# Will this change to a Trainium2 kernel pass its check?

The kernel runs 3 model parts in a row (beit, qwen317, starcoder3) on the 8 cores of one Trainium2 chip. It is written with Tile and Bass and kept as a source tree under src/, which a build step joins into one file. The check builds it, runs it in the instruction-level simulator with the race detector on, and compares the outputs with a reference. The source before the change passes.

## The change

~~~diff
--- a/src/common/exchange.py
+++ b/src/common/exchange.py
@@ -15,13 +15,14 @@
         assert engines.bit_count() == ENGINES[rank], (arm, rank)
         for out, src in sends:
             k.nc.gpsimd.remote_dma(out(rank), src, k.sem[landed], k.sem["first_sent"], pid=first % CORES, routing_id=arm.pa.rid, dma_engine_mask=engines)
-def first_waits(k, engine, landed, count, sent=0):
+def first_waits(k, engine, landed, sent=0):
     for arm in engine.switch_core_id(n=128):
         rank = arm.logical % CORES
         if sent:
             engine.wait_ge(k.sem["first_sent"], sent * ENGINES[rank])
         if rank == 0:
-            engine.wait_ge(k.sem[landed], count * FIRST)
+            for name, count in landed.items():
+                engine.wait_ge(k.sem[name], count * FIRST)
         elif not sent:
             engine.nop()
 
--- a/src/main.py
+++ b/src/main.py
@@ -31,6 +31,11 @@
 LOCAL = [*stream.names(), *counts.SEMS, *consts.SEMS, *b_load.SEMS, *b_fold.SEMS, *b_ln1.SEMS, *b_attn.SEMS, *b_oproj.SEMS, *b_mlp.SEMS, *b_tail.SEMS,
          *q_load.SEMS, *q_qkv.SEMS, *q_attn.SEMS, *q_oproj.SEMS, *mlp.SEMS, *s_norm.SEMS, *s_mlp.SEMS]
 REMOTE = [*b_attn.REMOTE, *b_oproj.REMOTE, *b_mlp.REMOTE, *b_tail.REMOTE, *q_oproj.REMOTE, *mlp.REMOTE, *s_norm.REMOTE, *s_mlp.REMOTE]
+def store_last(k):
+    for a in range(2):
+        out = k.outs[2][a * 128 : (a + 1) * 128, :].rearrange("(r q) (j c) -> j q r c", q=16, j=8)
+        for j in range(8):
+            k.nc.sync.dma_start(out=out[j], in_=k.sb("y2_sb")[16 * j : 16 * j + 16, a, :, :])
 def tile_stack_beit_qwen317_starcoder3_kernel(tc, ins, outs):
     nc = tc.nc
     base = -(-nc.sbuf_base // 32) * 32
@@ -43,7 +48,6 @@
         k = Kit(tc, ins, outs, plan)
         k.y0_all = nc.dram_tensor("y0_all", [640, 1024], BF)
         k.y1_all = nc.dram_tensor("y1_all", [256, 2048], BF)
-        k.y2_all = nc.dram_tensor("y2_all", [256, 3072], BF)
         k.sem = sems.take(tc, LOCAL, REMOTE)
         used = [n for n in plan.tensors if n not in (*second.FIRST_USED, *third.FIRST_USED)]
         end1, end2, end3 = (k.sem[f"end{n}"] for n in (1, 2, 3))
@@ -60,14 +64,15 @@
             second.act(k)
             second.dve(k)
             second.pool(k)
-        nc.sync.dma_start(out=outs[1][:, :], in_=k.y1_all[:, :])
         with tc.If(rank == 0):
-            nc.sync.dma_start(out=outs[0][:, :], in_=k.y0_all[:, :])
-        with tc.tile_critical(name="last", done={(end3, 1): [*k.memory(third.USED), k.y2_all[:, :]]}):
+            nc.sync.dma_start(out=outs[0][:, :], in_=k.y0_all[:, :], max_dma_last_dim=1024)
+            nc.sync.dma_start(out=outs[1][:, :], in_=k.y1_all[:, :], max_dma_last_dim=1024)
+        with tc.tile_critical(name="last", done={(end3, 1): k.memory(third.USED)}):
             third.sp(k)
             third.pe(k)
             third.act(k)
             third.dve(k)
             third.pool(k)
-        nc.sync.dma_start(out=outs[2][:, :], in_=k.y2_all[:, :])
+        with tc.If(rank == 0):
+            store_last(k)
 
--- a/src/qwen/plan.py
+++ b/src/qwen/plan.py
@@ -17,7 +17,7 @@
     wide, _ = stack(ACTS, ("q_h_all", (128, 2, 8, 256), BF), ("q_h2_all", (128, 2, 8, 256), BF))
     turned = stack(ACTS + 8_192, ("q_hT0", (128, 16, 128), BF))[0] + stack(ACTS + 30_720, ("q_hT1", (128, 16, 128), BF))[0]
     part, _ = stack(ACTS + 30_720, ("q_part", (128, 2, 2048), BF))
-    acts, end = stack(ACTS + 40_960, ("q_x1T", (128, 2, 256), F32), ("q_h2T", (128, 2, 256), BF), ("q_y1T", (128, 2, 256), BF), ("q_y1", (128, 2, 256), BF),
+    acts, end = stack(ACTS + 40_960, ("q_x1T", (128, 2, 256), F32), ("q_h2T", (128, 2, 256), BF), ("q_y1T", (128, 2, 384), BF), ("q_y1", (128, 2, 256), BF),
                       *mlp.ROWS, ("r_sq", (128, 2, 256), F32), ("r_g", (128, 2, 384), F32), ("r_tok", (128, 2, 64), F32), ("r_rs", (128, 2, 16), F32),
                       ("s_mom", (128, 2, 48), F32), ("s_h", (128, 2, 384), BF))
     assert end <= ACTS + 58_880, end - ACTS
--- a/src/sections/second.py
+++ b/src/sections/second.py
@@ -7,7 +7,7 @@
 from src.star import mlp as s_mlp
 from src.star import norm as s_norm
 Q, S = q_mlp.M, s_mlp.M
-FIRST_USED = ("q_recv", "q_y1T", "q_y1", "m_hid", "m_silu", "s_mom", "s_t", "s_h", "s_h_all", "s_wup", "s_wdown", "s_bd", "s_res", "s_part", "s_recv")
+FIRST_USED = ("q_recv", "q_y1T", "q_y1", "m_hid", "m_silu", "s_mom", "s_t", "s_h", "s_h_all", "s_wup", "s_wdown", "s_bd", "s_res", "s_part", "s_recv", "s_xa", "s_xb", "s_xr")
 USED = (*FIRST_USED, "b_y0", "ident", "pick", "ones32", "twos32", "eps5", "eps6", "warm", "vecs2", "q_h2_all", "q_wgu", "q_wdown", "q_part", "q_x1T",
         "r_sq", "r_g", "r_tok", "r_rs")
 def pe(k):
@@ -59,11 +59,13 @@
     q_mlp.up_dve(k, 4)
     s_norm.moments_dve(k, 0)
     s_norm.norm_dve(k, 0)
+    s_norm.order_dve(k, 0)
     q_mlp.up_dve(k, 5)
     mlp.down_dve(k, Q, 1)
     s_norm.out_dve(k, 1)
     s_norm.moments_dve(k, 1)
     s_norm.norm_dve(k, 1)
+    s_norm.order_dve(k, 1)
     mlp.down_dve(k, S, 0)
 def pool(k):
     b_tail.rows_pool(k)
@@ -82,8 +84,6 @@
     for name, count in (("m_ed", 7), ("m_ea", 7), ("f_p", 6)):
         sp.wait_ge(k.sem[name], count)
     sp.nop().then_inc(k.sem["end2"], 1)
-    exchange.first_waits(k, sp, "y0_in", 5)
-    for name, count in (("y1_in", 64),):
-        sp.wait_ge(k.sem[name], count)
+    exchange.first_waits(k, sp, {"y0_in": 5, "y1_in": 2})
     sp.nop().then_inc(k.sem["end2"], 1)
 
--- a/src/sections/third.py
+++ b/src/sections/third.py
@@ -1,9 +1,9 @@
 from src.common import exchange, mlp
 from src.star import mlp as s_mlp
 S = s_mlp.M
-FIRST_USED = ("s_y2",)
-USED = ("spread", "vecs2", "m_hid", "s_h_all", "s_wup", "s_wdown", "s_part", "s_recv", "s_res", "s_y2")
-SENDS = {"a_sent": 5, "h_sent": 4, "d_sent": 5, "y_sent": 4, "p_sent": 6, "sent": 14}
+FIRST_USED = ("s_y2", "y2_sb")
+USED = ("spread", "vecs2", "m_hid", "s_h_all", "s_wup", "s_wdown", "s_part", "s_recv", "s_res", *FIRST_USED)
+SENDS = {"a_sent": 5, "h_sent": 4, "d_sent": 5, "y_sent": 4, "p_sent": 6, "sent": 4}
 def pe(k):
     s_mlp.up_pe(k, 3)
     s_mlp.up_pe(k, 4)
@@ -25,10 +25,8 @@
     s_mlp.rows_pool(k, 1)
 def sp(k):
     sp = k.nc.sync
-    for a in range(2):
-        sp.wait_ge(k.sem[f"y2_in{a}"], 48)
     for name, n in SENDS.items():
         sp.wait_ge(k.sem[name], n * exchange.SENT)
-    exchange.first_waits(k, sp, "y0_in", 5, sent=5)
+    exchange.first_waits(k, sp, {"y2_in": 2}, sent=9)
     sp.nop().then_inc(k.sem["end3"], 1)
 
--- a/src/star/load.py
+++ b/src/star/load.py
@@ -3,7 +3,7 @@
 from src.qwen.load import END as QWEN_END
 WUP = QWEN_END
 BDOWN = WUP + CHUNKS
-WDOWN = BDOWN + 3
+WDOWN = BDOWN + 1
 END = WDOWN + 2 * CHUNKS
 def loads(k):
     out = []
@@ -11,9 +11,8 @@
     for c in range(CHUNKS):
         at = slice(c * CHUNK, (c + 1) * CHUNK)
         out.append((k.sb("s_wup")[:, :, at], up[:, :, at], free))
-    bias = k.ins["starcoder3_b_down"][:].rearrange("(n j c) -> n j c", n=3, j=8)
-    for n in range(3):
-        out.append((k.sb("s_bd")[:, n, :], bias[n].unsqueeze(1).to_broadcast([8, 16, 128]), None))
+    bias = k.ins["starcoder3_b_down"][:].rearrange("(j c) -> j c", j=8)
+    out.append((k.sb("s_bd")[:], bias.unsqueeze(1).to_broadcast([8, 16, 384]), None))
     down = rows(k, "starcoder3_w_down")
     windows = (("m_u", 4), ("p_in0", 16)), (("m_u", 6), ("h3_in0", 16)), (("p_in1", 16),)
     for m in range(2 * CHUNKS):
--- a/src/star/mlp.py
+++ b/src/star/mlp.py
@@ -5,8 +5,8 @@
 from src.star import load
 from src.star.config import FT
 SEMS = ("z_b", "z_p", "z_y")
-REMOTE = ("y2_in0", "y2_in1")
-PLACES = 3
+REMOTE = ("y2_in",)
+BLOCK = 384
 class M:
     down, down_load, part, recv = "s_wdown", load.WDOWN, "s_part", "s_recv"
     unit, half, first, chunks, sent = 6, 2, 8, 6, 64
@@ -32,31 +32,23 @@
     op.then_inc(s["m_h"], 1)
 def bias_pool(k, a):
     nc, s = k.nc.gpsimd, k.sem
-    for n in range(PLACES):
-        stream.landed(k, nc, load.BDOWN + n)
-    nc.wait_ge(s["f_rows"], a + 1)
-    for n in range(PLACES):
-        y1 = k.sb("q_y1")[:, a, n % 2 * 128 : n % 2 * 128 + 128]
-        nc.tensor_tensor(k.sb("s_res")[:, a, n, :], y1, k.sb("s_bd")[:, n, :], ADD).then_inc(s["z_b"], 1)
+    stream.landed(k, nc, load.BDOWN)
+    nc.wait_ge(s["f_rows"], 2 * a + 2)
+    nc.tensor_tensor(k.sb("s_res")[:, a, :], k.sb("s_xr")[:, a, :], k.sb("s_bd")[:], ADD).then_inc(s["z_b"], 1)
 def sum_pe(k, a):
     nc, s, recv = k.nc.tensor, k.sem, k.sb("s_recv")[:, a, :]
     nc.wait_ge(s[f"p_in{2 + a}"], exchange.LANDED)
     nc.wait_ge(*((s["z_y"], 1) if a else (s["f_d"], 12)))
-    for n in range(PLACES):
-        for j in range(8):
-            sel = k.sb("spread")[:, 112 - 16 * j : 240 - 16 * j]
-            at = (8 * n + j) * 128
-            mm = nc.matmul(k.bank(3)[:, n * 128 : (n + 1) * 128], sel, recv[:, at : at + 128], start=j == 0, stop=j == 7)
+    for j in range(8):
+        sel = k.sb("spread")[:, 112 - 16 * j : 240 - 16 * j]
+        mm = nc.matmul(k.bank(3)[:, 0:BLOCK], sel, recv[:, j * BLOCK : (j + 1) * BLOCK], start=j == 0, stop=j == 7)
     mm.then_inc(s["z_p"], 1)
 def rows_dve(k, a):
     nc, s = k.nc.vector, k.sem
-    nc.wait_ge(s["z_b"], PLACES * (a + 1))
+    nc.wait_ge(s["z_b"], a + 1)
     nc.wait_ge(s["z_p"], a + 1)
-    ps = k.bank(3)[:, 0 : PLACES * 128].rearrange("p (n c) -> p n c", n=PLACES)
-    nc.tensor_tensor(k.sb("s_y2")[:, a, :, :], ps, k.sb("s_res")[:, a, :, :], ADD).then_inc(s["z_y"], 1)
+    nc.tensor_tensor(k.sb("s_y2")[:, a, :], k.bank(3)[:, 0:BLOCK], k.sb("s_res")[:, a, :], ADD).then_inc(s["z_y"], 1)
 def rows_pool(k, a):
     k.nc.gpsimd.wait_ge(k.sem["z_y"], a + 1)
-    for n in range(PLACES):
-        out = k.y2_all[a * 128 : (a + 1) * 128, n * 1024 : (n + 1) * 1024]
-        exchange.spread(k, out, k.sb("s_y2")[:, a, n, :], "R (j q) c -> S (R q) (j c)", f"y2_in{a}", "sent", q=16)
+    exchange.to_first(k, [(lambda rank: k.sb("y2_sb")[:, a, rank, :], k.sb("s_y2")[:, a, :])], "y2_in")
 
--- a/src/star/norm.py
+++ b/src/star/norm.py
@@ -3,15 +3,16 @@
 from src.common.counts import ROOT_STAR, STAT_STAR
 from src.common.kit import ACT, ADD, FREE, MUL, SUB
 from src.star.config import D, FT, WRAP
-SEMS = ("f_p", "f_d", "f_sq", "f_rows")
+SEMS = ("f_p", "f_d", "f_sq", "f_x", "f_rows")
 REMOTE = ("h3_in0", "h3_in1", "y1_in")
+ROWS, RES = 256, 384
 def sum_pe(k, a):
     nc, s = k.nc.tensor, k.sem
     nc.wait_ge(s[f"p_in{a}"], exchange.LANDED)
     nc.wait_ge(*((s["f_d"], 4) if a else (s["root"], ROOT_STAR)))
     rows.add_up(k, k.bank(3), k.sb("q_recv")[:, a, :], WRAP).then_inc(s["f_p"], 1)
 def out_dve(k, a):
-    nc, s, y1 = k.nc.vector, k.sem, k.sb("q_y1T")[:, a, :]
+    nc, s, y1 = k.nc.vector, k.sem, k.sb("q_y1T")[:, a, 0:256]
     nc.wait_ge(s["f_p"], 3 * a + 1)
     nc.tensor_tensor(y1, k.bank(3)[:, 0:256], k.sb("q_x1T")[:, a, :], ADD).then_inc(s["f_d"], 1)
     nc.wait_ge(s["f_d"], 8 * a + 1)
@@ -23,15 +24,21 @@
 def out_act(k, a):
     nc, s = k.nc.scalar, k.sem
     nc.wait_ge(s["f_d"], 8 * a + 1)
-    nc.activation(k.sb("r_sq")[:, a, :], k.sb("q_y1T")[:, a, :], ACT.Square).then_inc(s["f_sq"], 1)
+    nc.activation(k.sb("r_sq")[:, a, :], k.sb("q_y1T")[:, a, 0:256], ACT.Square).then_inc(s["f_sq"], 1)
+def order_dve(k, a):
+    nc, s, y1 = k.nc.vector, k.sem, k.sb("q_y1T")[:, a, :]
+    nc.tensor_copy(y1[:, 256:384], y1[:, 0:128]).then_inc(s["f_x"], 1)
+    if a:
+        nc.wait_ge(s["f_rows"], 2)
+    nc.tensor_copy(k.sb("s_xa")[:].rearrange("p (t j q) -> p t j q", t=2, q=16), y1[:, 0:256].rearrange("p (j t q) -> p t j q", t=2, q=16))
+    nc.wait_ge(s["f_x"], 2 * a + 1)
+    nc.tensor_copy(k.sb("s_xb")[:].rearrange("p (t j q) -> p t j q", t=3, q=16), y1.rearrange("p (j t q) -> p t j q", t=3, q=16)).then_inc(s["f_x"], 1)
 def rows_pe(k, a):
-    nc, s = k.nc.tensor, k.sem
-    nc.wait_ge(s["f_d"], 8 * a + 1)
-    if a:
-        nc.wait_ge(s["f_rows"], a)
-    for n in range(2):
-        at = slice(n * 128, (n + 1) * 128)
-        t = nc.transpose(k.bank_bf(2)[:, at], k.sb("q_y1T")[:, a, at], k.sb("ident")[:])
+    nc, s, ps = k.nc.tensor, k.sem, k.bank_bf(2)
+    nc.wait_ge(s["f_x"], 2 * a + 2)
+    for n in range(5):
+        src = k.sb("s_xa")[:, n * 128 : (n + 1) * 128] if n < 2 else k.sb("s_xb")[:, (n - 2) * 128 : (n - 1) * 128]
+        t = nc.transpose(ps[:, n * 128 : (n + 1) * 128], src, k.sb("ident")[:])
     t.then_inc(s["f_p"], 1)
 def total_pe(k, a):
     nc, s, tok = k.nc.tensor, k.sem, k.sb("r_tok")[:, a, :]
@@ -41,12 +48,13 @@
 def rows_act(k, a):
     nc, s = k.nc.scalar, k.sem
     nc.wait_ge(s["f_p"], 3 * a + 3)
-    nc.activation(k.sb("q_y1")[:, a, :], k.bank_bf(2)[:, 0:256], ACT.Copy).then_inc(s["f_rows"], 1)
+    nc.activation(k.sb("q_y1")[:, a, :], k.bank_bf(2)[:, 0:ROWS], ACT.Copy).then_inc(s["f_rows"], 1)
+    nc.activation(k.sb("s_xr")[:, a, :], k.bank_bf(2)[:, ROWS : ROWS + RES], ACT.Copy).then_inc(s["f_rows"], 1)
 def rows_pool(k, a):
-    k.nc.gpsimd.wait_ge(k.sem["f_rows"], a + 1)
-    for n in range(2):
-        out = k.y1_all[a * 128 : (a + 1) * 128, n * 1024 : (n + 1) * 1024]
-        exchange.spread(k, out, k.sb("q_y1")[:, a, n * 128 : (n + 1) * 128], "R (j q) c -> S (R q) (j c)", "y1_in", "sent", q=16)
+    k.nc.gpsimd.wait_ge(k.sem["f_rows"], 2 * a + 1)
+    def place(rank):
+        return k.y1_all[a * 128 + 16 * rank : a * 128 + 16 * rank + 16, :].rearrange("q (j c) -> j q c", j=8)
+    exchange.to_first(k, [(place, k.sb("q_y1")[:, a, :])], "y1_in")
 def moments_dve(k, a):
     nc, s, ps = k.nc.vector, k.sem, k.bank(3)
     mean, sq, var = (k.sb("s_mom")[:, a, n * 16 : (n + 1) * 16] for n in range(3))
@@ -61,7 +69,7 @@
     nc.wait_ge(s["f_d"], 8 * a + 4)
     nc.activation(k.sb("r_rs")[:, a, :], k.sb("s_mom")[:, a, 32:48], ACT.Sqrt, bias=k.sb("eps5")[:]).then_inc(s["root"], 1)
 def norm_dve(k, a):
-    nc, s, rs, y1 = k.nc.vector, k.sem, k.sb("r_rs")[:, a, :], k.sb("q_y1T")[:, a, :]
+    nc, s, rs, y1 = k.nc.vector, k.sem, k.sb("r_rs")[:, a, :], k.sb("q_y1T")[:, a, 0:256]
     t, g, h = k.sb("s_t")[:, a, :], k.sb("r_g")[:, a, :], k.sb("s_h")[:, a, :]
     nc.tensor_tensor(rows.tiles(t), rows.tiles(y1), rows.each_tile(k.sb("s_mom")[:, a, 0:16], WRAP), SUB).then_inc(s["f_d"], 1)
     nc.wait_ge(s["root"], ROOT_STAR + a + 1)
--- a/src/star/plan.py
+++ b/src/star/plan.py
@@ -2,12 +2,15 @@
 from src.common.kit import BF, F32
 from src.common.layout import ACTS, W1, W2
 def plan():
-    up, end = stack(W1, ("s_wup", (128, 24, 768), BF), ("s_bd", (128, 3, 128), BF), ("s_res", (128, 2, 3, 128), F32))
+    up, end = stack(W1, ("s_wup", (128, 24, 768), BF), ("s_bd", (128, 384), BF), ("s_res", (128, 2, 384), F32),
+                    ("s_xa", (128, 256), BF), ("s_xb", (128, 384), BF), ("s_xr", (128, 2, 384), BF))
     assert end <= W2
-    recv, end = stack(W2 + 8_192, ("s_recv", (128, 2, 3072), BF), ("s_y2", (128, 2, 3, 128), BF), ("s_t", (128, 2, 256), F32))
+    recv, end = stack(W2 + 8_192, ("s_recv", (128, 2, 3072), BF), ("s_y2", (128, 2, 384), BF), ("s_t", (128, 2, 256), F32))
     assert end <= W2 + 24_576
     down, _ = stack(W2 + 24_576, ("s_wdown", (128, 6, 3072), BF))
+    outs, end = stack(W2 + 73_728, ("y2_sb", (128, 2, 8, 384), BF))
+    assert end <= ACTS
     wide, end = stack(ACTS + 16_384, ("s_h_all", (128, 2, 8, 384), BF), ("s_part", (128, 2, 3072), BF))
     assert end == ACTS + 40_960
-    return up + recv + down + wide
+    return up + recv + down + outs + wide
 
~~~

## Review

The change moves the y1 and y2 outputs to core rank 0 through exchange.to_first and places new tiles s_xa, s_xb, s_xr and y2_sb. What do exchange.to_first, spread and first_waits do, and which counts do they raise?

~~~text
$ cat -n src/common/exchange.py | sed -n '1,80p'
1	from concourse.replica_groups import get_dma_mask_from_physical, logical_to_physical_core_id
2	from src.common.kit import CORES
3	LANDED, SENT = 16, 16
4	ENGINES = (16, 16, 16, 16, 8, 8, 8, 8)
5	FIRST = sum(ENGINES)
6	def spread(k, out, src, pattern, landed, sent, **sizes):
7	    k.nc.gpsimd.remote_dma_broadcast_einops(out, src, k.sem[landed], k.sem[sent], repeat=pattern, sizes=sizes or None)
8	def scatter(k, out, src, pattern, landed, sent, **sizes):
9	    k.nc.gpsimd.remote_dma_broadcast_einops(out, src, k.sem[landed], k.sem[sent], rearrange=pattern, sizes=sizes or None)
10	def to_first(k, sends, landed):
11	    for arm in k.nc.gpsimd.switch_core_id(n=128):
12	        rank = arm.logical % CORES
13	        first = logical_to_physical_core_id(arm.logical - rank, arm.node_id_4)
14	        engines = get_dma_mask_from_physical(arm.pa.phys, first)
15	        assert engines.bit_count() == ENGINES[rank], (arm, rank)
16	        for out, src in sends:
17	            k.nc.gpsimd.remote_dma(out(rank), src, k.sem[landed], k.sem["first_sent"], pid=first % CORES, routing_id=arm.pa.rid, dma_engine_mask=engines)
18	def first_waits(k, engine, landed, count, sent=0):
19	    for arm in engine.switch_core_id(n=128):
20	        rank = arm.logical % CORES
21	        if sent:
22	            engine.wait_ge(k.sem["first_sent"], sent * ENGINES[rank])
23	        if rank == 0:
24	            engine.wait_ge(k.sem[landed], count * FIRST)
25	        elif not sent:
26	            engine.nop()
~~~

Lines 10 to 17 show that to_first hands landed and first_sent to remote_dma; line 22 waits for first_sent in units of ENGINES[rank], line 24 for landed in units of FIRST, the sum of ENGINES (line 5). The diff waits sent=9 and y1_in, y2_in of 2. The new order_dve and rows_pe in src/star/norm.py copy q_y1T into s_xa and s_xb ahead of five transposes. What order of operations, waits and counts stands in src/star/norm.py before the change?

~~~text
$ cat -n src/star/norm.py | sed -n '1,80p'
1	from src.common import exchange, rows
2	from src.common.consts import column
3	from src.common.counts import ROOT_STAR, STAT_STAR
4	from src.common.kit import ACT, ADD, FREE, MUL, SUB
5	from src.star.config import D, FT, WRAP
6	SEMS = ("f_p", "f_d", "f_sq", "f_rows")
7	REMOTE = ("h3_in0", "h3_in1", "y1_in")
8	def sum_pe(k, a):
9	    nc, s = k.nc.tensor, k.sem
10	    nc.wait_ge(s[f"p_in{a}"], exchange.LANDED)
11	    nc.wait_ge(*((s["f_d"], 4) if a else (s["root"], ROOT_STAR)))
12	    rows.add_up(k, k.bank(3), k.sb("q_recv")[:, a, :], WRAP).then_inc(s["f_p"], 1)
13	def out_dve(k, a):
14	    nc, s, y1 = k.nc.vector, k.sem, k.sb("q_y1T")[:, a, :]
15	    nc.wait_ge(s["f_p"], 3 * a + 1)
16	    nc.tensor_tensor(y1, k.bank(3)[:, 0:256], k.sb("q_x1T")[:, a, :], ADD).then_inc(s["f_d"], 1)
17	    nc.wait_ge(s["f_d"], 8 * a + 1)
18	    tok = k.sb("r_tok")[:, a, :].rearrange("p (h s q) -> p s h q", h=2, q=16)
19	    halves = y1.rearrange("p (h n q) -> p h q n", h=2, q=16)
20	    nc.tensor_reduce(tok[:, 0, :, :], halves, axis=FREE, op=ADD)
21	    nc.wait_ge(s["f_sq"], a + 1)
22	    nc.tensor_reduce(tok[:, 1, :, :], k.sb("r_sq")[:, a, :].rearrange("p (h n q) -> p h q n", h=2, q=16), axis=FREE, op=ADD).then_inc(s["stat"], 1)
23	def out_act(k, a):
24	    nc, s = k.nc.scalar, k.sem
25	    nc.wait_ge(s["f_d"], 8 * a + 1)
26	    nc.activation(k.sb("r_sq")[:, a, :], k.sb("q_y1T")[:, a, :], ACT.Square).then_inc(s["f_sq"], 1)
27	def rows_pe(k, a):
28	    nc, s = k.nc.tensor, k.sem
29	    nc.wait_ge(s["f_d"], 8 * a + 1)
30	    if a:
31	        nc.wait_ge(s["f_rows"], a)
32	    for n in range(2):
33	        at = slice(n * 128, (n + 1) * 128)
34	        t = nc.transpose(k.bank_bf(2)[:, at], k.sb("q_y1T")[:, a, at], k.sb("ident")[:])
35	    t.then_inc(s["f_p"], 1)
36	def total_pe(k, a):
37	    nc, s, tok = k.nc.tensor, k.sem, k.sb("r_tok")[:, a, :]
38	    nc.wait_ge(s["stat"], STAT_STAR + a + 1)
39	    nc.matmul(k.bank(3)[:, 256:288], k.sb("twos32")[:].to_broadcast([128, 128]), tok[:, 0:32], start=True, stop=False)
40	    nc.matmul(k.bank(3)[:, 256:288], k.sb("ones32")[:].to_broadcast([128, 128]), tok[:, 32:64], start=False, stop=True).then_inc(s["f_p"], 1)
41	def rows_act(k, a):
42	    nc, s = k.nc.scalar, k.sem
43	    nc.wait_ge(s["f_p"], 3 * a + 3)
44	    nc.activation(k.sb("q_y1")[:, a, :], k.bank_bf(2)[:, 0:256], ACT.Copy).then_inc(s["f_rows"], 1)
45	def rows_pool(k, a):
46	    k.nc.gpsimd.wait_ge(k.sem["f_rows"], a + 1)
47	    for n in range(2):
48	        out = k.y1_all[a * 128 : (a + 1) * 128, n * 1024 : (n + 1) * 1024]
49	        exchange.spread(k, out, k.sb("q_y1")[:, a, n * 128 : (n + 1) * 128], "R (j q) c -> S (R q) (j c)", "y1_in", "sent", q=16)
50	def moments_dve(k, a):
51	    nc, s, ps = k.nc.vector, k.sem, k.bank(3)
52	    mean, sq, var = (k.sb("s_mom")[:, a, n * 16 : (n + 1) * 16] for n in range(3))
53	    nc.wait_ge(s["f_p"], 3 * a + 2)
54	    nc.tensor_scalar(mean, ps[:, 256:272], 1.0 / D, 0.0, MUL, ADD).then_inc(s["f_d"], 1)
55	    nc.wait_ge(s["f_d"], 8 * a + 2)
56	    nc.tensor_tensor(sq, mean, mean, MUL).then_inc(s["f_d"], 1)
57	    nc.wait_ge(s["f_d"], 8 * a + 3)
58	    nc.scalar_tensor_tensor(var, ps[:, 272:288], 1.0 / D, sq, MUL, SUB).then_inc(s["f_d"], 1)
59	def root_act(k, a):
60	    nc, s = k.nc.scalar, k.sem
61	    nc.wait_ge(s["f_d"], 8 * a + 4)
62	    nc.activation(k.sb("r_rs")[:, a, :], k.sb("s_mom")[:, a, 32:48], ACT.Sqrt, bias=k.sb("eps5")[:]).then_inc(s["root"], 1)
63	def norm_dve(k, a):
64	    nc, s, rs, y1 = k.nc.vector, k.sem, k.sb("r_rs")[:, a, :], k.sb("q_y1T")[:, a, :]
65	    t, g, h = k.sb("s_t")[:, a, :], k.sb("r_g")[:, a, :], k.sb("s_h")[:, a, :]
66	    nc.tensor_tensor(rows.tiles(t), rows.tiles(y1), rows.each_tile(k.sb("s_mom")[:, a, 0:16], WRAP), SUB).then_inc(s["f_d"], 1)
67	    nc.wait_ge(s["root"], ROOT_STAR + a + 1)
68	    nc.reciprocal(rs, rs).then_inc(s["flip"], 1)
69	    nc.wait_ge(s["flip"], ROOT_STAR + a + 1)
70	    nc.wait_ge(s["f_d"], 8 * a + 5)
71	    nc.tensor_tensor(rows.tiles(t), rows.tiles(t), rows.each_tile(rs, WRAP), MUL).then_inc(s["f_d"], 1)
72	    nc.wait_ge(s["f_d"], 8 * a + 6)
73	    for lo, hi in ((0, WRAP), (WRAP, FT)):
74	        gain = rows.each_token(column(k, "starcoder3_g_m", lo, hi - lo), hi - lo)
75	        op = nc.tensor_tensor(rows.tiles(g[:, lo * 16 : hi * 16]), rows.tiles(t[:, 0 : (hi - lo) * 16]), gain, MUL)
76	    op.then_inc(s["f_d"], 1)
77	    nc.wait_ge(s["f_d"], 8 * a + 7)
78	    nc.tensor_tensor(rows.tiles(h), rows.tiles(g), rows.each_token(column(k, "starcoder3_b_m", 0, FT), FT), ADD).then_inc(s["f_d"], 1)
79	def norm_pool(k, a):
80	    k.nc.gpsimd.wait_ge(k.sem["f_d"], 8 * a + 8)
~~~

The sections in src/sections/second.py carry the new order_dve calls and the changed end2 waits. In what order does each engine run its steps in the second section before the change?

~~~text
$ cat -n src/sections/second.py | sed -n '1,80p'
1	from src.beit import tail as b_tail
2	from src.beit.load import END as BEIT_END
3	from src.common import exchange, mlp, stream
4	from src.qwen import load as q_load
5	from src.qwen import mlp as q_mlp
6	from src.star import load as s_load
7	from src.star import mlp as s_mlp
8	from src.star import norm as s_norm
9	Q, S = q_mlp.M, s_mlp.M
10	FIRST_USED = ("q_recv", "q_y1T", "q_y1", "m_hid", "m_silu", "s_mom", "s_t", "s_h", "s_h_all", "s_wup", "s_wdown", "s_bd", "s_res", "s_part", "s_recv")
11	USED = (*FIRST_USED, "b_y0", "ident", "pick", "ones32", "twos32", "eps5", "eps6", "warm", "vecs2", "q_h2_all", "q_wgu", "q_wdown", "q_part", "q_x1T",
12	        "r_sq", "r_g", "r_tok", "r_rs")
13	def pe(k):
14	    for u in (0, 1, 2):
15	        q_mlp.up_pe(k, u)
16	    mlp.down_pe(k, Q, 0)
17	    q_mlp.up_pe(k, 3)
18	    s_norm.sum_pe(k, 0)
19	    q_mlp.up_pe(k, 4)
20	    s_norm.total_pe(k, 0)
21	    q_mlp.up_pe(k, 5)
22	    mlp.down_pe(k, Q, 1)
23	    s_norm.rows_pe(k, 0)
24	    s_mlp.up_pe(k, 0)
25	    s_mlp.up_pe(k, 1)
26	    s_norm.sum_pe(k, 1)
27	    s_mlp.up_pe(k, 2)
28	    s_norm.total_pe(k, 1)
29	    mlp.down_pe(k, S, 0)
30	    s_norm.rows_pe(k, 1)
31	def act(k):
32	    k.warm("Silu", 3)
33	    for u in (0, 1, 2):
34	        q_mlp.up_act(k, u)
35	    mlp.down_act(k, Q, 0)
36	    q_mlp.up_act(k, 3)
37	    s_norm.out_act(k, 0)
38	    q_mlp.up_act(k, 4)
39	    s_norm.root_act(k, 0)
40	    k.warm("Silu", 6)
41	    q_mlp.up_act(k, 5)
42	    mlp.down_act(k, Q, 1)
43	    s_norm.rows_act(k, 0)
44	    k.warm("Gelu_apprx_tanh", 4)
45	    for u in (0, 1):
46	        s_mlp.up_act(k, u)
47	    s_norm.out_act(k, 1)
48	    s_mlp.up_act(k, 2)
49	    s_norm.root_act(k, 1)
50	    k.warm("Gelu_apprx_tanh", 5)
51	    mlp.down_act(k, S, 0)
52	    s_norm.rows_act(k, 1)
53	def dve(k):
54	    for u in (0, 1, 2):
55	        q_mlp.up_dve(k, u)
56	    mlp.down_dve(k, Q, 0)
57	    q_mlp.up_dve(k, 3)
58	    s_norm.out_dve(k, 0)
59	    q_mlp.up_dve(k, 4)
60	    s_norm.moments_dve(k, 0)
61	    s_norm.norm_dve(k, 0)
62	    q_mlp.up_dve(k, 5)
63	    mlp.down_dve(k, Q, 1)
64	    s_norm.out_dve(k, 1)
65	    s_norm.moments_dve(k, 1)
66	    s_norm.norm_dve(k, 1)
67	    mlp.down_dve(k, S, 0)
68	def pool(k):
69	    b_tail.rows_pool(k)
70	    mlp.down_pool(k, Q, 0)
71	    s_norm.norm_pool(k, 0)
72	    mlp.down_pool(k, Q, 1)
73	    s_norm.rows_pool(k, 0)
74	    s_mlp.bias_pool(k, 0)
75	    s_norm.norm_pool(k, 1)
76	    mlp.down_pool(k, S, 0)
77	    s_norm.rows_pool(k, 1)
78	    s_mlp.bias_pool(k, 1)
79	def sp(k):
80	    sp = k.nc.sync
~~~

The section lists show the engine orders: order_dve(0) would stand before up_dve(5), while on PE up_pe(5) and down_pe(Q, 1) stand ahead of rows_pe(0). Hazards: s_xa, s_xb and s_xr bytes past s_res, y2_sb bytes written remotely, bank 2 now 640 columns, f_rows doubled, sent counts, shifted ACTS tiles. What does src/qwen/plan.py place in W1, W2 and ACTS?

~~~text
$ cat -n src/qwen/plan.py | sed -n '1,60p'
1	from src.common import mlp
2	from src.common.arena import stack
3	from src.common.kit import BF, F32
4	from src.common.layout import ACTS, TAIL, W1, W2
5	def plan():
6	    weights, end = stack(W2, ("q_wqkv", (128, 16, 512), BF), ("q_wo", (128, 2, 2048), BF), ("q_wgu", (128, 3, 2, 16, 256), BF), ("q_wdown", (128, 6, 2048), BF))
7	    assert end == ACTS
8	    early, end = stack(TAIL, ("q_ss", (16, 2), F32), ("q_ss_all", (128, 2), F32), ("q_cs", (128, 2, 2, 64), BF), ("q_gn", (128, 2, 128), BF))
9	    attn, end = stack(W1, ("q_tab", (128, 2, 4, 3, 64), F32), ("q_un", (128, 2, 512), F32), ("q_rope", (128, 2, 4, 3, 64), F32), ("q_junk", (128, 3, 128), BF),
10	                      ("q_qk", (128, 2, 3, 128), BF), ("q_qkT", (128, 2, 3, 128), BF), ("q_v", (128, 2, 128), BF), ("q_p", (128, 2, 2, 256), BF),
11	                      ("q_pT", (128, 2, 4, 128), BF), ("q_mixT", (128, 2, 2, 128), BF), ("q_small", (128, 64), F32))
12	    assert end <= W1 + 27_136, end - W1
13	    handed, _ = stack(W1 + 27_136, ("b_hg", (128, 2, 256), BF))
14	    recv, end = stack(W1 + 35_328, ("q_recv_o", (128, 2, 2048), BF))
15	    assert end == W2
16	    recv2, _ = stack(W2, ("q_recv", (128, 2, 2048), BF))
17	    wide, _ = stack(ACTS, ("q_h_all", (128, 2, 8, 256), BF), ("q_h2_all", (128, 2, 8, 256), BF))
18	    turned = stack(ACTS + 8_192, ("q_hT0", (128, 16, 128), BF))[0] + stack(ACTS + 30_720, ("q_hT1", (128, 16, 128), BF))[0]
19	    part, _ = stack(ACTS + 30_720, ("q_part", (128, 2, 2048), BF))
20	    acts, end = stack(ACTS + 40_960, ("q_x1T", (128, 2, 256), F32), ("q_h2T", (128, 2, 256), BF), ("q_y1T", (128, 2, 256), BF), ("q_y1", (128, 2, 256), BF),
21	                      *mlp.ROWS, ("r_sq", (128, 2, 256), F32), ("r_g", (128, 2, 384), F32), ("r_tok", (128, 2, 64), F32), ("r_rs", (128, 2, 16), F32),
22	                      ("s_mom", (128, 2, 48), F32), ("s_h", (128, 2, 384), BF))
23	    assert end <= ACTS + 58_880, end - ACTS
24	    return weights + early + attn + handed + recv + recv2 + wide + turned + part + acts
~~~

src/qwen/plan.py puts q_wdown from W2 + 73,728, where the diff puts y2_sb, and q_recv_o from W1 + 35,328 up to W2, which s_bd through s_xr share. The section lists put mlp.down steps around the new DVE work. Which waits, banks and semaphores do the shared steps of src/common/mlp.py use, and do they touch bank 2?

~~~text
$ cat -n src/common/mlp.py | sed -n '1,80p'
1	from src.common import exchange, stream
2	from src.common.kit import ACT, BF
3	CHUNKS, CHUNK = 3, 256
4	SEMS = ("m_u", "m_s", "m_h", "m_d", "m_ed", "m_ea", "p_sent")
5	REMOTE = ("p_in0", "p_in1", "p_in2", "p_in3")
6	ROWS = [("m_hid", (128, 2, 6, 128), BF), ("m_silu", (128, 2, CHUNK), BF)]
7	def free(k, engine, M, u):
8	    if u % CHUNKS == 0 and M.first:
9	        engine.wait_ge(k.sem["m_d"], M.before * (u // CHUNKS + 1))
10	def down_pe(k, M, a):
11	    nc, s = k.nc.tensor, k.sem
12	    nc.wait_ge(s["m_h"], M.unit + CHUNKS * (a + 1))
13	    for c in range(M.chunks):
14	        n = M.first + M.chunks * a + c
15	        if c >= 4:
16	            nc.wait_ge(s["m_ea" if c % 2 else "m_ed"], (n - 4) // 2 + 1)
17	        elif c == 0 and n:
18	            nc.wait_ge(s["m_ed"], n // 2)
19	            nc.wait_ge(s["m_ea"], n // 2)
20	        for m in range(6):
21	            if a == 0 and c == 0:
22	                stream.landed(k, nc, M.down_load + m)
23	            mm = nc.matmul(k.bank(4 + c % 4), k.sb("m_hid")[:, a, m, :], k.sb(M.down)[:, m, c * 512 : (c + 1) * 512], start=m == 0, stop=m == 5)
24	        mm.then_inc(s["m_d"], 1)
25	def down_dve(k, M, a):
26	    empty(k, k.nc.vector, M, a, 0)
27	def down_act(k, M, a):
28	    empty(k, k.nc.scalar, M, a, 1)
29	def empty(k, engine, M, a, odd):
30	    s = k.sem
31	    if M.sent:
32	        engine.wait_ge(s["p_sent"], M.sent)
33	    for c in range(odd, M.chunks, 2):
34	        engine.wait_ge(s["m_d"], M.first + M.chunks * a + c + 1)
35	        out, ps = k.sb(M.part)[:, a, c * 512 : (c + 1) * 512], k.bank(4 + c % 4)
36	        if odd:
37	            engine.activation(out, ps, ACT.Copy).then_inc(s["m_ea"], 1)
38	        else:
39	            engine.tensor_copy(out, ps).then_inc(s["m_ed"], 1)
40	def down_pool(k, M, a):
41	    nc, s, n = k.nc.gpsimd, k.sem, M.first + M.chunks * (a + 1)
42	    nc.wait_ge(s["m_ed"], n // 2)
43	    nc.wait_ge(s["m_ea"], n // 2)
44	    exchange.scatter(k, k.sb(M.recv)[:, a, :], k.sb(M.part)[:, a, :], "R (S q) c -> S (R q) c", f"p_in{M.half + a}", "p_sent")
~~~

The section lists name q_mlp.up_pe units 0 to 5. Which weight tile does each Q unit read, which bank does it fill, and what do its waits depend on in src/qwen/mlp.py?

~~~text
$ cat -n src/qwen/mlp.py | sed -n '1,70p'
1	from src.common import exchange, stream
2	from src.common.kit import ACT, MUL
3	from src.common.mlp import CHUNK, CHUNKS
4	from src.qwen import load
5	from src.qwen.config import FT
6	class M:
7	    down, down_load, part, recv = "q_wdown", load.WDOWN, "q_part", "q_recv"
8	    unit, half, first, chunks, sent = 0, 0, 0, 4, 32
9	def up_pe(k, u):
10	    nc, s, a, c = k.nc.tensor, k.sem, u // CHUNKS, u % CHUNKS
11	    if a == 0:
12	        stream.landed(k, nc, load.WGU + 2 * c)
13	        stream.landed(k, nc, load.WGU + 2 * c + 1)
14	    if c == 0:
15	        nc.wait_ge(s[f"h2_in{a}"], exchange.LANDED)
16	    if u >= 2:
17	        nc.wait_ge(s["m_h"], u - 1)
18	    for n in range(4):
19	        for j in range(FT):
20	            w = k.sb("q_wgu")[:, c, n // 2, j, n % 2 * 128 : n % 2 * 128 + 128]
21	            mm = nc.matmul(k.bank(u % 2)[:, n * 128 : (n + 1) * 128], w, k.sb("q_h2_all")[:, a, :, j * 16 : (j + 1) * 16], start=j == 0, stop=j == FT - 1)
22	    mm.then_inc(s["m_u"], 1)
23	def up_act(k, u):
24	    nc, s = k.nc.scalar, k.sem
25	    nc.wait_ge(s["m_u"], u + 1)
26	    if u >= 2:
27	        nc.wait_ge(s["m_h"], u - 1)
28	    nc.activation(k.sb("m_silu")[:, u % 2, :], k.bank(u % 2)[:, 0:CHUNK], ACT.Silu).then_inc(s["m_s"], 1)
29	def up_dve(k, u):
30	    nc, s, a, c = k.nc.vector, k.sem, u // CHUNKS, u % CHUNKS
31	    nc.wait_ge(s["m_s"], u + 1)
32	    out = k.sb("m_hid")[:, a, 2 * c : 2 * c + 2, :].rearrange("p m t -> p (m t)")
33	    nc.tensor_tensor(out, k.bank(u % 2)[:, CHUNK : 2 * CHUNK], k.sb("m_silu")[:, u % 2, :], MUL).then_inc(s["m_h"], 1)
~~~

The section lists name s_mlp steps in the second and third sections. Which waits, banks and sends stand in src/star/mlp.py before the change, ahead of sum_pe and rows_pool?

~~~text
$ cat -n src/star/mlp.py | sed -n '1,65p'
1	from src.common import exchange, mlp, stream
2	from src.common.consts import column
3	from src.common.kit import ACT, ADD
4	from src.common.mlp import CHUNK, CHUNKS
5	from src.star import load
6	from src.star.config import FT
7	SEMS = ("z_b", "z_p", "z_y")
8	REMOTE = ("y2_in0", "y2_in1")
9	PLACES = 3
10	class M:
11	    down, down_load, part, recv = "s_wdown", load.WDOWN, "s_part", "s_recv"
12	    unit, half, first, chunks, sent = 6, 2, 8, 6, 64
13	    before = 4
14	def up_pe(k, u):
15	    nc, s, a, c, n = k.nc.tensor, k.sem, u // CHUNKS, u % CHUNKS, M.unit + u
16	    if a == 0:
17	        stream.landed(k, nc, load.WUP + c)
18	    if c == 0:
19	        nc.wait_ge(s[f"h3_in{a}"], exchange.LANDED)
20	    nc.wait_ge(s["m_h"], n - 1)
21	    for m in range(2):
22	        for j in range(FT):
23	            w = k.sb("s_wup")[:, j, c * CHUNK + m * 128 : c * CHUNK + m * 128 + 128]
24	            mm = nc.matmul(k.bank(n % 2)[:, m * 128 : (m + 1) * 128], w, k.sb("s_h_all")[:, a, :, j * 16 : (j + 1) * 16], start=j == 0, stop=j == FT - 1)
25	    mm.then_inc(s["m_u"], 1)
26	def up_act(k, u):
27	    nc, s, a, c, n = k.nc.scalar, k.sem, u // CHUNKS, u % CHUNKS, M.unit + u
28	    mlp.free(k, nc, M, u)
29	    nc.wait_ge(s["m_u"], n + 1)
30	    for m in (2 * c, 2 * c + 1):
31	        op = nc.activation(k.sb("m_hid")[:, a, m, :], k.bank(n % 2)[:, m % 2 * 128 : m % 2 * 128 + 128], ACT.Gelu_apprx_tanh, bias=column(k, "starcoder3_b_up", m))
32	    op.then_inc(s["m_h"], 1)
33	def bias_pool(k, a):
34	    nc, s = k.nc.gpsimd, k.sem
35	    for n in range(PLACES):
36	        stream.landed(k, nc, load.BDOWN + n)
37	    nc.wait_ge(s["f_rows"], a + 1)
38	    for n in range(PLACES):
39	        y1 = k.sb("q_y1")[:, a, n % 2 * 128 : n % 2 * 128 + 128]
40	        nc.tensor_tensor(k.sb("s_res")[:, a, n, :], y1, k.sb("s_bd")[:, n, :], ADD).then_inc(s["z_b"], 1)
41	def sum_pe(k, a):
42	    nc, s, recv = k.nc.tensor, k.sem, k.sb("s_recv")[:, a, :]
43	    nc.wait_ge(s[f"p_in{2 + a}"], exchange.LANDED)
44	    nc.wait_ge(*((s["z_y"], 1) if a else (s["f_d"], 12)))
45	    for n in range(PLACES):
46	        for j in range(8):
47	            sel = k.sb("spread")[:, 112 - 16 * j : 240 - 16 * j]
48	            at = (8 * n + j) * 128
49	            mm = nc.matmul(k.bank(3)[:, n * 128 : (n + 1) * 128], sel, recv[:, at : at + 128], start=j == 0, stop=j == 7)
50	    mm.then_inc(s["z_p"], 1)
51	def rows_dve(k, a):
52	    nc, s = k.nc.vector, k.sem
53	    nc.wait_ge(s["z_b"], PLACES * (a + 1))
54	    nc.wait_ge(s["z_p"], a + 1)
55	    ps = k.bank(3)[:, 0 : PLACES * 128].rearrange("p (n c) -> p n c", n=PLACES)
56	    nc.tensor_tensor(k.sb("s_y2")[:, a, :, :], ps, k.sb("s_res")[:, a, :, :], ADD).then_inc(s["z_y"], 1)
57	def rows_pool(k, a):
58	    k.nc.gpsimd.wait_ge(k.sem["z_y"], a + 1)
59	    for n in range(PLACES):
60	        out = k.y2_all[a * 128 : (a + 1) * 128, n * 1024 : (n + 1) * 1024]
61	        exchange.spread(k, out, k.sb("s_y2")[:, a, n, :], "R (j q) c -> S (R q) (j c)", f"y2_in{a}", "sent", q=16)
~~~

The shared steps in mlp.py, star/mlp.py and qwen/mlp.py use banks 0, 1, 3 and 4 to 7. The diff doubles f_rows, replaces y2_in0 and y2_in1 and lowers the sent target to 4. Which lines of src wait on or increment f_rows, f_x, first_sent, sent, y0_in, y1_in, y2_in or z_b?

~~~text
$ grep -rnE 'f_rows|f_x|first_sent|"sent"|y[012]_in|z_b|PLACES|to_first|first_waits|BDOWN|y[12]_all' src
src/qwen/oproj.py:74:    exchange.spread(k, k.sb("q_h2_all")[:, a, :, :], k.sb("q_h2T")[:, a, :], "R p c -> S p R c", f"h2_in{a}", "sent")
src/main.py:45:        k.y1_all = nc.dram_tensor("y1_all", [256, 2048], BF)
src/main.py:46:        k.y2_all = nc.dram_tensor("y2_all", [256, 3072], BF)
src/main.py:57:        with tc.tile_critical(name="hidden", done={(end2, 1): k.memory(second.USED), (end2, 2): [k.y0_all[:, :], k.y1_all[:, :]]}):
src/main.py:63:        nc.sync.dma_start(out=outs[1][:, :], in_=k.y1_all[:, :])
src/main.py:66:        with tc.tile_critical(name="last", done={(end3, 1): [*k.memory(third.USED), k.y2_all[:, :]]}):
src/main.py:72:        nc.sync.dma_start(out=outs[2][:, :], in_=k.y2_all[:, :])
src/sections/third.py:6:SENDS = {"a_sent": 5, "h_sent": 4, "d_sent": 5, "y_sent": 4, "p_sent": 6, "sent": 14}
src/sections/third.py:29:        sp.wait_ge(k.sem[f"y2_in{a}"], 48)
src/sections/third.py:32:    exchange.first_waits(k, sp, "y0_in", 5, sent=5)
src/sections/second.py:85:    exchange.first_waits(k, sp, "y0_in", 5)
src/sections/second.py:86:    for name, count in (("y1_in", 64),):
src/common/counts.py:1:SEMS = ("root", "flip", "stat", "sent", "first_sent", "end1", "end2", "end3")
src/common/exchange.py:10:def to_first(k, sends, landed):
src/common/exchange.py:17:            k.nc.gpsimd.remote_dma(out(rank), src, k.sem[landed], k.sem["first_sent"], pid=first % CORES, routing_id=arm.pa.rid, dma_engine_mask=engines)
src/common/exchange.py:18:def first_waits(k, engine, landed, count, sent=0):
src/common/exchange.py:22:            engine.wait_ge(k.sem["first_sent"], sent * ENGINES[rank])
src/beit/tail.py:7:REMOTE = ("y_in0", "y_in1", "ss_in0", "ss_in1", "y0_in")
src/beit/tail.py:74:    exchange.to_first(k, [(place(a), k.sb("b_y0")[:, a, :]) for a in range(TILES)], "y0_in")
src/star/norm.py:6:SEMS = ("f_p", "f_d", "f_sq", "f_rows")
src/star/norm.py:7:REMOTE = ("h3_in0", "h3_in1", "y1_in")
src/star/norm.py:31:        nc.wait_ge(s["f_rows"], a)
src/star/norm.py:44:    nc.activation(k.sb("q_y1")[:, a, :], k.bank_bf(2)[:, 0:256], ACT.Copy).then_inc(s["f_rows"], 1)
src/star/norm.py:46:    k.nc.gpsimd.wait_ge(k.sem["f_rows"], a + 1)
src/star/norm.py:48:        out = k.y1_all[a * 128 : (a + 1) * 128, n * 1024 : (n + 1) * 1024]
src/star/norm.py:49:        exchange.spread(k, out, k.sb("q_y1")[:, a, n * 128 : (n + 1) * 128], "R (j q) c -> S (R q) (j c)", "y1_in", "sent", q=16)
src/star/norm.py:81:    exchange.spread(k, k.sb("s_h_all")[:, a, :, :], k.sb("s_h")[:, a, :], "R p c -> S p R c", f"h3_in{a}", "sent")
src/star/mlp.py:7:SEMS = ("z_b", "z_p", "z_y")
src/star/mlp.py:8:REMOTE = ("y2_in0", "y2_in1")
src/star/mlp.py:9:PLACES = 3
src/star/mlp.py:35:    for n in range(PLACES):
src/star/mlp.py:36:        stream.landed(k, nc, load.BDOWN + n)
src/star/mlp.py:37:    nc.wait_ge(s["f_rows"], a + 1)
src/star/mlp.py:38:    for n in range(PLACES):
src/star/mlp.py:40:        nc.tensor_tensor(k.sb("s_res")[:, a, n, :], y1, k.sb("s_bd")[:, n, :], ADD).then_inc(s["z_b"], 1)
src/star/mlp.py:45:    for n in range(PLACES):
src/star/mlp.py:53:    nc.wait_ge(s["z_b"], PLACES * (a + 1))
src/star/mlp.py:55:    ps = k.bank(3)[:, 0 : PLACES * 128].rearrange("p (n c) -> p n c", n=PLACES)
src/star/mlp.py:59:    for n in range(PLACES):
src/star/mlp.py:60:        out = k.y2_all[a * 128 : (a + 1) * 128, n * 1024 : (n + 1) * 1024]
(43 lines in all)
~~~

f_rows rises only in rows_act. The load indexes shift behind BDOWN once two entries go. How does src/common/stream.py map an index to a queue, a semaphore and a count, and does the number of entries matter there?

~~~text
$ cat -n src/common/stream.py | sed -n '1,60p'
1	from src.common.sems import RING
2	def names():
3	    return [f"ring{n}" for n in range(RING)]
4	def issue(k, loads, first):
5	    sp = k.nc.sync
6	    for n, (out, src, credit) in enumerate(loads, first):
7	        if n >= RING:
8	            sp.wait_ge(k.sem[f"ring{n % RING}"], 16 * (n // RING))
9	        for name, count in credit or ():
10	            sp.wait_ge(k.sem[name], count)
11	        sp.dma_start(out=out, in_=src).then_inc(k.sem[f"ring{n % RING}"], 16)
12	def landed(k, engine, n):
13	    engine.wait_ge(k.sem[f"ring{n % RING}"], 16 * (n // RING + 1))
~~~

stream.py maps index n to semaphore ring n % RING and, in landed, to the count 16 * (n // RING + 1). The sections decide what the Pool engine holds ahead of the y2 sends. What order and waits does src/sections/third.py hold before the change, with which SENDS and y2 waits?

~~~text
$ cat -n src/sections/third.py | sed -n '1,40p'
1	from src.common import exchange, mlp
2	from src.star import mlp as s_mlp
3	S = s_mlp.M
4	FIRST_USED = ("s_y2",)
5	USED = ("spread", "vecs2", "m_hid", "s_h_all", "s_wup", "s_wdown", "s_part", "s_recv", "s_res", "s_y2")
6	SENDS = {"a_sent": 5, "h_sent": 4, "d_sent": 5, "y_sent": 4, "p_sent": 6, "sent": 14}
7	def pe(k):
8	    s_mlp.up_pe(k, 3)
9	    s_mlp.up_pe(k, 4)
10	    s_mlp.sum_pe(k, 0)
11	    s_mlp.up_pe(k, 5)
12	    mlp.down_pe(k, S, 1)
13	    s_mlp.sum_pe(k, 1)
14	def act(k):
15	    for u in (3, 4, 5):
16	        s_mlp.up_act(k, u)
17	    mlp.down_act(k, S, 1)
18	def dve(k):
19	    s_mlp.rows_dve(k, 0)
20	    mlp.down_dve(k, S, 1)
21	    s_mlp.rows_dve(k, 1)
22	def pool(k):
23	    s_mlp.rows_pool(k, 0)
24	    mlp.down_pool(k, S, 1)
25	    s_mlp.rows_pool(k, 1)
26	def sp(k):
27	    sp = k.nc.sync
28	    for a in range(2):
29	        sp.wait_ge(k.sem[f"y2_in{a}"], 48)
30	    for name, n in SENDS.items():
31	        sp.wait_ge(k.sem[name], n * exchange.SENT)
32	    exchange.first_waits(k, sp, "y0_in", 5, sent=5)
33	    sp.nop().then_inc(k.sem["end3"], 1)
~~~

The diff grows q_y1T in src/qwen/plan.py, so the tiles stacked behind it shift. Which lines of src still read or write q_y1T, q_y1, s_res, s_y2, s_bd, r_g, r_sq, r_tok or x_p?

~~~text
$ grep -rnE '"(q_y1T|q_y1|s_res|s_y2|s_bd|r_g|r_sq|r_tok|r_rs|x_p|b_xown|b_mixT|b_lsa)"' src
src/qwen/plan.py:20:    acts, end = stack(ACTS + 40_960, ("q_x1T", (128, 2, 256), F32), ("q_h2T", (128, 2, 256), BF), ("q_y1T", (128, 2, 256), BF), ("q_y1", (128, 2, 256), BF),
src/qwen/plan.py:21:                      *mlp.ROWS, ("r_sq", (128, 2, 256), F32), ("r_g", (128, 2, 384), F32), ("r_tok", (128, 2, 64), F32), ("r_rs", (128, 2, 16), F32),
src/qwen/oproj.py:7:SEMS = ("x_o", "x_ed", "x_ea", "x_p", "x_d", "x_sq")
src/qwen/oproj.py:45:    rows.add_up(k, k.bank(3), k.sb("q_recv_o")[:, a, :], FT).then_inc(s["x_p"], 1)
src/qwen/oproj.py:49:    nc.matmul(k.bank(3)[:, 256:272], k.sb("ones32")[:].to_broadcast([128, 128]), k.sb("r_tok")[:, a, 0:16], start=True, stop=True).then_inc(s["x_p"], 1)
src/qwen/oproj.py:52:    nc.wait_ge(s["x_p"], 2 * a + 1)
src/qwen/oproj.py:57:    nc.tensor_tensor(rows.tiles(k.sb("r_g")[:, a, 0:256]), rows.tiles(x1), gain, MUL).then_inc(s["x_d"], 1)
src/qwen/oproj.py:59:    nc.tensor_reduce(k.sb("r_tok")[:, a, 0:16], rows.by_token(k.sb("r_sq")[:, a, :]), axis=FREE, op=ADD).then_inc(s["stat"], 1)
src/qwen/oproj.py:63:    nc.activation(k.sb("r_sq")[:, a, :], k.sb("q_x1T")[:, a, :], ACT.Square).then_inc(s["x_sq"], 1)
src/qwen/oproj.py:64:    nc.wait_ge(s["x_p"], 2 * a + 2)
src/qwen/oproj.py:65:    nc.activation(k.sb("r_rs")[:, a, :], k.bank(3)[:, 256:272], ACT.Sqrt, bias=k.sb("eps6")[:], scale=1.0 / D).then_inc(s["root"], 1)
src/qwen/oproj.py:67:    nc, s, rs = k.nc.vector, k.sem, k.sb("r_rs")[:, a, :]
src/qwen/oproj.py:71:    nc.tensor_tensor(rows.tiles(k.sb("q_h2T")[:, a, :]), rows.tiles(k.sb("r_g")[:, a, 0:256]), rows.each_tile(rs, FT), MUL).then_inc(s["x_d"], 1)
src/sections/third.py:4:FIRST_USED = ("s_y2",)
src/sections/third.py:5:USED = ("spread", "vecs2", "m_hid", "s_h_all", "s_wup", "s_wdown", "s_part", "s_recv", "s_res", "s_y2")
src/sections/first.py:139:    for name, count in (("x_p", 4), ("t_a", 9), ("root", counts.ROOT_QMLP + 2), ("x_d", 6), ("h2_in0", 16)):
src/sections/second.py:10:FIRST_USED = ("q_recv", "q_y1T", "q_y1", "m_hid", "m_silu", "s_mom", "s_t", "s_h", "s_h_all", "s_wup", "s_wdown", "s_bd", "s_res", "s_part", "s_recv")
src/sections/second.py:12:        "r_sq", "r_g", "r_tok", "r_rs")
src/beit/plan.py:19:                      ("b_lsa", (80, 1024), BF), ("b_mixo", (80, 1024), BF), ("b_mixT", (128, 8, 80), BF), ("b_bv", (128, 128), BF),
src/beit/plan.py:20:                      ("b_xown", (80, 1024), BF), ("b_bn", (128, 5, 2, 6), F32), ("b_mv", (128, 5, 2), F32), ("b_rs", (128, 5), F32),
src/beit/load.py:18:    out = [(k.sb(name)[:], k.ins[src][:].partition_broadcast(80), None) for name, src in (("b_bo", "beit_b_o"), ("b_lsa", "beit_ls_a"))]
src/beit/load.py:21:        out.append((k.sb("b_xown")[a * 16 : (a + 1) * 16, :], x[bass.ds(pid * 16 + i * 128, 16), :], None))
src/beit/oproj.py:24:            mm = nc.matmul(quarter(k, n), k.sb("b_mixT")[:, j, :], k.sb("b_wo")[:, j, n * QUARTER : (n + 1) * QUARTER], start=j == 0, stop=j == FT - 1)
src/beit/oproj.py:39:    nc.tensor_tensor(xb[:], k.sb("b_bo")[:], k.sb("b_lsa")[:], MUL).then_inc(s, 1)
src/beit/oproj.py:41:    nc.tensor_tensor(xb[:], xb[:], k.sb("b_xown")[:], ADD).then_inc(s, 1)
src/beit/oproj.py:53:    nc.tensor_copy(k.sb("b_mixT")[:, 0:HALF, :], k.bank_bf(0)[:, 0 : HALF * OWN].rearrange("p (j t) -> p j t", t=OWN)).then_inc(s["o_d"], 1)
src/beit/oproj.py:58:        nc.tensor_tensor(x1[:, at], quarter(k, n), k.sb("b_lsa")[:, at], MUL).then_inc(s["o_d"], 1)
src/beit/oproj.py:83:    nc.activation(k.sb("b_mixT")[:, HALF:FT, :], k.bank_bf(1)[:, 0 : HALF * OWN].rearrange("p (j t) -> p j t", t=OWN), ACT.Copy).then_inc(s["o_a"], 1)
src/star/norm.py:14:    nc, s, y1 = k.nc.vector, k.sem, k.sb("q_y1T")[:, a, :]
src/star/norm.py:18:    tok = k.sb("r_tok")[:, a, :].rearrange("p (h s q) -> p s h q", h=2, q=16)
src/star/norm.py:22:    nc.tensor_reduce(tok[:, 1, :, :], k.sb("r_sq")[:, a, :].rearrange("p (h n q) -> p h q n", h=2, q=16), axis=FREE, op=ADD).then_inc(s["stat"], 1)
src/star/norm.py:26:    nc.activation(k.sb("r_sq")[:, a, :], k.sb("q_y1T")[:, a, :], ACT.Square).then_inc(s["f_sq"], 1)
src/star/norm.py:34:        t = nc.transpose(k.bank_bf(2)[:, at], k.sb("q_y1T")[:, a, at], k.sb("ident")[:])
src/star/norm.py:37:    nc, s, tok = k.nc.tensor, k.sem, k.sb("r_tok")[:, a, :]
src/star/norm.py:44:    nc.activation(k.sb("q_y1")[:, a, :], k.bank_bf(2)[:, 0:256], ACT.Copy).then_inc(s["f_rows"], 1)
src/star/norm.py:49:        exchange.spread(k, out, k.sb("q_y1")[:, a, n * 128 : (n + 1) * 128], "R (j q) c -> S (R q) (j c)", "y1_in", "sent", q=16)
src/star/norm.py:62:    nc.activation(k.sb("r_rs")[:, a, :], k.sb("s_mom")[:, a, 32:48], ACT.Sqrt, bias=k.sb("eps5")[:]).then_inc(s["root"], 1)
src/star/norm.py:64:    nc, s, rs, y1 = k.nc.vector, k.sem, k.sb("r_rs")[:, a, :], k.sb("q_y1T")[:, a, :]
src/star/norm.py:65:    t, g, h = k.sb("s_t")[:, a, :], k.sb("r_g")[:, a, :], k.sb("s_h")[:, a, :]
src/star/mlp.py:39:        y1 = k.sb("q_y1")[:, a, n % 2 * 128 : n % 2 * 128 + 128]
(47 lines in all)
~~~

Plans place q_wdown and q_recv_o under the new tiles. Open: the split rule of max_dma_last_dim and remote_dma's limits for SBUF. Does the changed kernel pass the check?

## Verdict

1. The change sends y1 and y2 to rank 0 alone, reorders rows through s_xa and s_xb, and stores y2 from y2_sb.
2. y2_sb lies on q_wdown (qwen/plan.py 6). A remote write follows sum_pe, which waits p_in2 (star/mlp.py 43); rank 0 sends its part after down_pe(S, 0), which stands behind down_pe(Q, 1) on PE (second.py 22, 29). Closed.
3. s_xa, s_xb and s_xr lie on q_recv_o half 1. DVE waited x_p 3 (qwen/oproj.py 52), after PE read that half; rows_act waits for PE. Closed.
4. The tiles stacked behind q_y1T in ACTS move by 512 bytes: the end is 58,368, under 58,880.
5. Bank 2 holds 640 bf16 columns. rows_pe(1) waits f_x 4, behind DVE's wait for f_rows 2, so both ACT copies are done. Closed.
6. order_dve(1) waits on rows_act(0), which needs up_dve(5), earlier on DVE, since down_pe(Q, 1) waits m_h 6 ahead of rows_pe(0) on PE. No cycle.
7. Counts: sent 14 - 4 - 6 = 4; first_sent 5 + 2 + 2 = 9; ring indexes shift together (stream.py 4-13).
8. Columns: tiles 2j+t and 3j+t match the destinations, bias and sums.
9. Weighs most: remote_dma into SBUF and max_dma_last_dim, whose limits were not read. Open, likely accepted.

Forecast: passes.

## The check

~~~text
tile_stack_beit_qwen317_starcoder3.py: 36 modules, 1661 lines
Relative error of output 0 in the simulator: 3.366e-03
Relative error of output 1 in the simulator: 4.791e-03
Relative error of output 2 in the simulator: 5.373e-03
1 passed
~~~

## What the pass rests on

The check passed, with errors of 3.366e-03, 4.791e-03 and 5.373e-03 in the three outputs. The f_x wait and DVE's f_rows wait may both be covered by other waits. What stands in bias_pool now, between the f_rows wait and the read of s_xr?

~~~text
$ cat -n src/star/mlp.py | sed -n '30,54p'
30	    for m in (2 * c, 2 * c + 1):
31	        op = nc.activation(k.sb("m_hid")[:, a, m, :], k.bank(n % 2)[:, m % 2 * 128 : m % 2 * 128 + 128], ACT.Gelu_apprx_tanh, bias=column(k, "starcoder3_b_up", m))
32	    op.then_inc(s["m_h"], 1)
33	def bias_pool(k, a):
34	    nc, s = k.nc.gpsimd, k.sem
35	    stream.landed(k, nc, load.BDOWN)
36	    nc.wait_ge(s["f_rows"], 2 * a + 2)
37	    nc.tensor_tensor(k.sb("s_res")[:, a, :], k.sb("s_xr")[:, a, :], k.sb("s_bd")[:], ADD).then_inc(s["z_b"], 1)
38	def sum_pe(k, a):
39	    nc, s, recv = k.nc.tensor, k.sem, k.sb("s_recv")[:, a, :]
40	    nc.wait_ge(s[f"p_in{2 + a}"], exchange.LANDED)
41	    nc.wait_ge(*((s["z_y"], 1) if a else (s["f_d"], 12)))
42	    for j in range(8):
43	        sel = k.sb("spread")[:, 112 - 16 * j : 240 - 16 * j]
44	        mm = nc.matmul(k.bank(3)[:, 0:BLOCK], sel, recv[:, j * BLOCK : (j + 1) * BLOCK], start=j == 0, stop=j == 7)
45	    mm.then_inc(s["z_p"], 1)
46	def rows_dve(k, a):
47	    nc, s = k.nc.vector, k.sem
48	    nc.wait_ge(s["z_b"], a + 1)
49	    nc.wait_ge(s["z_p"], a + 1)
50	    nc.tensor_tensor(k.sb("s_y2")[:, a, :], k.bank(3)[:, 0:BLOCK], k.sb("s_res")[:, a, :], ADD).then_inc(s["z_y"], 1)
51	def rows_pool(k, a):
52	    k.nc.gpsimd.wait_ge(k.sem["z_y"], a + 1)
53	    exchange.to_first(k, [(lambda rank: k.sb("y2_sb")[:, a, rank, :], k.sb("s_y2")[:, a, :])], "y2_in")
~~~

Pool also waits for the s_bd load ahead of f_rows, by index on a ring. Which value has RING in src/common/sems.py, and where else do f_rows, s_xr and f_x stand in the changed source?

~~~text
$ grep -rnE 'RING|f_rows|s_xr|f_x"' src
src/sections/second.py:10:FIRST_USED = ("q_recv", "q_y1T", "q_y1", "m_hid", "m_silu", "s_mom", "s_t", "s_h", "s_h_all", "s_wup", "s_wdown", "s_bd", "s_res", "s_part", "s_recv", "s_xa", "s_xb", "s_xr")
src/common/stream.py:1:from src.common.sems import RING
src/common/stream.py:3:    return [f"ring{n}" for n in range(RING)]
src/common/stream.py:7:        if n >= RING:
src/common/stream.py:8:            sp.wait_ge(k.sem[f"ring{n % RING}"], 16 * (n // RING))
src/common/stream.py:11:        sp.dma_start(out=out, in_=src).then_inc(k.sem[f"ring{n % RING}"], 16)
src/common/stream.py:13:    engine.wait_ge(k.sem[f"ring{n % RING}"], 16 * (n // RING + 1))
src/common/sems.py:1:RING = 6
src/star/norm.py:6:SEMS = ("f_p", "f_d", "f_sq", "f_x", "f_rows")
src/star/norm.py:30:    nc.tensor_copy(y1[:, 256:384], y1[:, 0:128]).then_inc(s["f_x"], 1)
src/star/norm.py:32:        nc.wait_ge(s["f_rows"], 2)
src/star/norm.py:34:    nc.wait_ge(s["f_x"], 2 * a + 1)
src/star/norm.py:35:    nc.tensor_copy(k.sb("s_xb")[:].rearrange("p (t j q) -> p t j q", t=3, q=16), y1.rearrange("p (j t q) -> p t j q", t=3, q=16)).then_inc(s["f_x"], 1)
src/star/norm.py:38:    nc.wait_ge(s["f_x"], 2 * a + 2)
src/star/norm.py:51:    nc.activation(k.sb("q_y1")[:, a, :], k.bank_bf(2)[:, 0:ROWS], ACT.Copy).then_inc(s["f_rows"], 1)
src/star/norm.py:52:    nc.activation(k.sb("s_xr")[:, a, :], k.bank_bf(2)[:, ROWS : ROWS + RES], ACT.Copy).then_inc(s["f_rows"], 1)
src/star/norm.py:54:    k.nc.gpsimd.wait_ge(k.sem["f_rows"], 2 * a + 1)
src/star/mlp.py:36:    nc.wait_ge(s["f_rows"], 2 * a + 2)
src/star/mlp.py:37:    nc.tensor_tensor(k.sb("s_res")[:, a, :], k.sb("s_xr")[:, a, :], k.sb("s_bd")[:], ADD).then_inc(s["z_b"], 1)
src/star/plan.py:6:                    ("s_xa", (128, 256), BF), ("s_xb", (128, 384), BF), ("s_xr", (128, 2, 384), BF))
~~~

Line 36 of src/star/mlp.py is the wait ahead of Pool's read of s_xr on line 37; line 54 of src/star/norm.py waits one count less, and lines 51 and 52 raise f_rows once each. RING is 6. Does the check fail when bias_pool waits for the first count only?

The change adds a second row copy on ACT: line 51 of src/star/norm.py fills q_y1 and line 52 fills s_xr, each raising f_rows by one. Pool adds s_xr in bias_pool, and the wait of 2a + 2 on line 36 of src/star/mlp.py covers the second copy. With 2a + 1 Pool passes after the first copy, which rows_pool already awaited, and the s_bd load does not wait for the second copy. The read of s_xr and ACT's write should then be unordered, a data race.

~~~diff
--- a/src/star/mlp.py
+++ b/src/star/mlp.py
@@ -33,7 +33,7 @@
 def bias_pool(k, a):
     nc, s = k.nc.gpsimd, k.sem
     stream.landed(k, nc, load.BDOWN)
-    nc.wait_ge(s["f_rows"], 2 * a + 2)
+    nc.wait_ge(s["f_rows"], 2 * a + 1)
     nc.tensor_tensor(k.sb("s_res")[:, a, :], k.sb("s_xr")[:, a, :], k.sb("s_bd")[:], ADD).then_inc(s["z_b"], 1)
 def sum_pe(k, a):
     nc, s, recv = k.nc.tensor, k.sem, k.sb("s_recv")[:, a, :]
~~~

The check likely fails with RaceCondition between ACT's write of s_xr (src/star/norm.py line 52) and Pool's read in bias_pool (src/star/mlp.py line 37).

~~~text
tile_stack_beit_qwen317_starcoder3.py: 36 modules, 1661 lines
E   concourse.bass_interp.WorkerRaceCondition: Worker process crashed during simulation: 1 (exit code 1), 2 (exit code 1), 3 (exit code 1), 4 (exit code 1), 5 (exit code 1), 6 (exit code 1), 7 (exit code 1), 8 (exit code 1)
E   Worker 1 raised bass_rust.RaceCondition: Single-core race (core 0)
E   READ(timed_kernel/s_xr_206) without proper synchronization with prior op WRITE(timed_kernel/s_xr_206) which is Activation instruction #133, but this READ is only synchronized with Activation instructions through #132.
E   Prior Instruction I-2920 : ACT Activation out=[dt.bfloat16@timed_kernel/s_xr_206_set:[[768, 128], [1, 384]]] in=[dt.bfloat16@psum_all_set+2304:[[8192, 128], [1, 384]], 0, 1, 0] func=ActivationFunctionType.Copy  update:S[f_rows]++1 layer=timed_kernel
E   Current Instruction I-4071 :  PL TensorTensor wait:S[f_rows]>=1 out=[dt.float32@timed_kernel/s_res_203_set:[[768, 128], [1, 384]]] in=[dt.bfloat16@timed_kernel/s_xr_206_set:[[768, 128], [1, 384]], dt.bfloat16@timed_kernel/s_bd_202_set:[[384, 128], [1, 384]]] op=AluOpType.add  update:S[z_b]++1 layer=timed_kernel
E   Prior WRITE AP: PhysicalAccessPattern(ap=[[768, 128], [1, 384]], offset=0, dtype=dt.bfloat16, dynamic_ap_info=None, memref='timed_kernel/s_xr_206', memsetref='timed_kernel/s_xr_206_set', shape_register=None, bass_ap=None)
E   Current READ AP: PhysicalAccessPattern(ap=[[768, 128], [1, 384]], offset=0, dtype=dt.bfloat16, dynamic_ap_info=None, memref='timed_kernel/s_xr_206', memsetref='timed_kernel/s_xr_206_set', shape_register=None, bass_ap=None)
E   Shadow view of prior WRITE:1761
E   Shadow view of current READ:1761
E   Prior Instruction Traceback:
E     File "test_sim_stack_beit_qwen317_starcoder3.py", line 1161, in test_tile_stack_beit_qwen317_starcoder3
E       _rtest()
E     File "test_sim_stack_beit_qwen317_starcoder3.py", line 867, in test_tile_stack_beit_qwen317_starcoder3
E       _ret = tile_stack_beit_qwen317_starcoder3_kernel(tc, ins, outs)
E     File "src/main.py:64, in tile_stack_beit_qwen317_starcoder3_kernel
E       sections_second__act(k)
E     File "src/sections/second.py:43, in sections_second__act
E       star_norm__rows_act(k, 0)
E     File "src/star/norm.py:52, in star_norm__rows_act
E       nc.activation(k.sb("s_xr")[:, a, :], k.bank_bf(2)[:, star_norm__ROWS : star_norm__ROWS + star_norm__RES], common_kit__ACT.Copy).then_inc(s["f_rows"], 1)
E   Current Instruction Traceback:
E     File "test_sim_stack_beit_qwen317_starcoder3.py", line 1161, in test_tile_stack_beit_qwen317_starcoder3
E       _rtest()
E     File "test_sim_stack_beit_qwen317_starcoder3.py", line 867, in test_tile_stack_beit_qwen317_starcoder3
E       _ret = tile_stack_beit_qwen317_starcoder3_kernel(tc, ins, outs)
E     File "src/main.py:66, in tile_stack_beit_qwen317_starcoder3_kernel
E       sections_second__pool(k)
E     File "src/sections/second.py:76, in sections_second__pool
E       star_mlp__bias_pool(k, 0)
E     File "src/star/mlp.py:37, in star_mlp__bias_pool
E       nc.tensor_tensor(k.sb("s_res")[:, a, :], k.sb("s_xr")[:, a, :], k.sb("s_bd")[:], common_kit__ADD).then_inc(s["z_b"], 1)
E   caused by RuntimeError: in instruction I-4071: OpDebugInfo(OpDebugInfoData { op_name: None, tensorizer_id: None, filename: Some("tile_stack_beit_qwen317_starcoder3.py"), lineno: Some(1164), bass_funcname: Some("star_mlp__bias_pool"), kernel_name: Some("test_tile_stack_beit_qwen317_starcoder3:timed_kernel"), 
E   (The other workers' errors are in this exception's `raised`, and on stderr.)
1 failed
~~~

## Why

In the changed kernel, ACT makes two copies out of bank 2 for each a in src/star/norm.py: line 51 fills q_y1, line 52 fills s_xr, and each raises f_rows by one. Pool's bias_pool in src/star/mlp.py waits for f_rows 2a + 2 before it reads s_xr, so the second copy is done. The check passed with that wait; with 2a + 1 it raised RaceCondition between ACT's write of s_xr and Pool's read in bias_pool. The runs do not isolate the rest: y2_sb on the bytes of q_wdown, the f_x waits, or the y1_in, y2_in and first_sent counts. In these runs, bias_pool held where its f_rows wait named the count raised by the ACT copy that fills the tile it reads, and failed at one less.

Read before the verdict: src/common/exchange.py:1-80, src/star/norm.py:1-80, src/sections/second.py:1-80, src/qwen/plan.py:1-60, src/common/mlp.py:1-80, src/qwen/mlp.py:1-70, src/star/mlp.py:1-65, src/common/stream.py:1-60, src/sections/third.py:1-40.
